# Will this change to a Trainium2 kernel pass its check?

The kernel runs 3 model parts in a row (tinystar, lstm, stablelm) on the 8 cores of one Trainium2 chip. It is written with Tile and Bass and kept as a source tree under src/, which a build step joins into one file. The check builds it, runs it in the instruction-level simulator with the race detector on, and compares the outputs with a reference. The source before the change passes.

## The change

~~~diff
--- a/src/schedule.py
+++ b/src/schedule.py
@@ -8,7 +8,7 @@
 from src.stablelm import inputs as s_inputs, load as s_load, plan as s_plan, project as s_project, qkv as s_qkv, rope, score, soft, value
 from src.stablelm.config import CHUNKS, HELD, K as K_BLOCKS, LOADS, SCORES, TURNS, VALUES
 from src.tinystar import attend, ffn, finish, load as t_load, plan as t_plan, project as t_project, qkv as t_qkv
-from src.tinystar.config import LAYERS, P, RUN
+from src.tinystar.config import LAYERS
 STAGES = ["setup"] + [f"t{i}.{s}" for i in range(LAYERS) for s in ("norm", "qkv", "attend", "proj", "up", "down")]
 STAGES += ["hand"] + [f"l{s}" for s in range(STEPS)] + ["end"]
 def all_spans():
@@ -22,7 +22,6 @@
     x_in = t_load.tokens(k)
     t_load.norms(k)
     t_load.weights(k, 0, "kv")
-    k.stream.hold(x_in[P - RUN :])
     t_load.weights(k, 0, "q")
     t_load.vectors(k)
     with k.exchange.session({f"kv{i}": k.arena.tile(f"t_kv_all{i}")[:] for i in range(LAYERS)}):
@@ -42,7 +41,6 @@
             if layer == 0:
                 for part in ("kv", "q"):
                     t_load.weights(k, 1, part)
-                s_load.weights(k)
                 l_load.input_weight(k)
             else:
                 l_load.weights(k)
@@ -53,7 +51,7 @@
             hT = t_qkv.normed(k, layer, 1)
             ffn.mlp(k, layer, hT, WARM_NORM if layer + 1 < LAYERS else 0)
             if layer == 1:
-                ahead.loads("down", None)
+                ahead.loads("down")
     return finish.rounded(k)
 def lstm(k, y0, y0T, between):
     slots = {n: flat(k.arena.tile(f"l_xT{n[1]}"), 2) for n in ("x1", "x2")}
@@ -66,23 +64,28 @@
         twice = l_start.state(k)
         l_start.own_block(k)
         between.turns("hand")
+        s_load.weights(k, "q", slots["x2"])
         states, banks = [k.arena.tile("l_state0")[:]], l_step.input_parts(k, 0)
         for s in range(STEPS):
             if s == 2:
                 l_project.step_rows(k, 1, states[2])
                 s_inputs.gather(k)
+            if s == 1:
+                s_load.weights(k, "k", states[1])
             l_step.state_part(k, s, banks, states[s])
             mine, twice = l_step.cell(k, s, banks, twice)
             states.append(l_step.spread(k, s, mine))
             between.sends(s, y0)
-            between.loads(s, slots["x3"] if s == HELD else None)
+            if s == HELD:
+                s_load.weights(k, "v", slots["x3"])
+            between.loads(s)
             if s not in (0, 2):
                 l_project.step_rows(k, s - 1, states[s])
             between.first(s)
             if s % PAIR == 1 and s + 1 < STEPS:
                 banks = l_step.input_parts(k, s + 1)
             between.then(s)
-            if s < 2:
+            if s == 0:
                 warm.products(k, WARM_EXCHANGE, 2)
         l_project.step_rows(k, STEPS - 1, states[STEPS])
         between.last()
@@ -96,9 +99,7 @@
             s_load.values(self.k, chunk - CHUNKS)
     def turn(self, chunk):
         s_load.turn(self.k, chunk, self.raw.pop(chunk))
-    def loads(self, s, arrived):
-        if arrived is not None:
-            self.k.stream.hold(arrived)
+    def loads(self, s):
         for chunk in LOADS.get(s, ()):
             self.load(chunk)
     def turns(self, s):
@@ -132,10 +133,11 @@
         self.turns(s)
         if s in SCORES:
             score.past(k, self.ps, self.qd, range(*SCORES[s]))
+        if s == 3:
+            self.p = soft.softmax(k, score.stored(k, self.ps))
         if s == 4:
-            p = soft.softmax(k, score.stored(k, self.ps))
             self.new_ps = value.new_part(k, self.qkv)
-            self.pd, self.ps = value.columns(k, p), value.start(k)
+            self.pd, self.ps = value.columns(k, self.p), value.start(k)
             self.values(s)
         if s == 5:
             s_load.out_weight(k)
--- a/src/stablelm/config.py
+++ b/src/stablelm/config.py
@@ -12,9 +12,9 @@
 CHUNK = 16
 CHUNKS = SEQS // CHUNK
 TURN = 4
-LOADS = {"down": (0, 1), 2: (2, 3, 4, 5, 6, 7), 3: (8, 9, 10, 11, 12), 4: (13, 14, 15)}
-TURNS = {"hand": (0, 1), "qkv": (2, 3, 4), 3: (5, 6), 4: (7,)}
+LOADS = {"down": (0, 1), 2: (2, 3, 4, 5, 6, 7), 3: (8, 9, 10), 4: (11, 12, 13, 14, 15)}
+TURNS = {"hand": (0, 1), "qkv": (2, 3), 3: (4, 5, 6, 7)}
 HELD = 2
-SCORES = {3: (0, 5), 4: (5, 8)}
+SCORES = {3: (0, 8)}
 VALUES = {4: (0, 4), 5: (4, 8)}
 
--- a/src/stablelm/load.py
+++ b/src/stablelm/load.py
@@ -9,10 +9,10 @@
         k.nc.sync.dma_start(out=bias[:, i * OWN_WIDTH : (i + 1) * OWN_WIDTH], in_=k.ins[f"stablelm_b_{name}"].unsqueeze(0))
     for i, name in enumerate(("cos", "sin")):
         k.nc.sync.dma_start(out=turn[:, i * ROT : (i + 1) * ROT], in_=k.ins[f"stablelm_{name}"].to_broadcast([P, ROT]))
-def weights(k):
-    tile = k.arena.tile("s_w_qkv")
-    src = lambda name: k.ins[f"stablelm_w_{name}"].rearrange("(k p) n -> p k n", p=P)
-    k.stream.load(tile, *[(tile[:, :, i * OWN_WIDTH : (i + 1) * OWN_WIDTH], src(name)) for i, name in enumerate("qkv")])
+def weights(k, name, arrived):
+    tile, at = k.arena.tile("s_w_qkv"), "qkv".index(name) * OWN_WIDTH
+    k.stream.hold(arrived)
+    k.stream.load(tile, (tile[:, :, at : at + OWN_WIDTH], k.ins[f"stablelm_w_{name}"].rearrange("(k p) n -> p k n", p=P)))
 def out_weight(k):
     tile = k.arena.tile("s_w_o")
     k.stream.load(tile, (tile[:], k.ins["stablelm_w_o"].rearrange("(k p) n -> p k n", p=P)))
--- a/src/stablelm/plan.py
+++ b/src/stablelm/plan.py
@@ -1,13 +1,13 @@
 from src.common import norm, params
 from src.common.arena import Span
 from src.common.kit import BF16, CORES, F32
-from src.stablelm.config import CHUNK, CHUNKS, HALF, HEAD, HI, K, LO, LOADS, OWN, OWN_WIDTH, P, PAST, ROT, SCORES, SEQS, TURNS
+from src.stablelm.config import CHUNK, CHUNKS, HALF, HEAD, HI, K, LO, LOADS, OWN, OWN_WIDTH, P, PAST, ROT, SEQS, TURNS
 PARAM_ROWS = 2 * K
 BANKS = {"s_params": (6,), "s_norm": (6, 7), "s_qkv": (4,), "s_qT": (6,), "s_scores": (7,), "s_soft": (4,), "s_pT": (7,), "s_new": (6,), "s_values": (4,), "s_out": (4,)}
 def spans():
     out = norm.spans("s", HALF, "l2", "l2") + params.spans("s", PARAM_ROWS, "hand", "hand", "l2")
     out += [
-        Span("s_w_qkv", [P, K, 3 * OWN_WIDTH], BF16, "t0.attend", "l2"),
+        Span("s_w_qkv", [P, K, 3 * OWN_WIDTH], BF16, "hand", "l2"),
         Span("s_w_o", [P, K, OWN_WIDTH], BF16, "l5", "l7"),
         Span("s_b_qkv", [1, 3 * OWN_WIDTH], BF16, "hand", "l2"),
         Span("s_turn", [P, 2 * ROT], BF16, "hand", "l2"),
@@ -19,11 +19,11 @@
         Span("s_q", [P, OWN_WIDTH], BF16, "l3", "l3"),
         Span("s_prod", [P, OWN_WIDTH], F32, "l3", "l3"),
         Span("s_own", [P, OWN], F32, "hand", "l4"),
-        Span("s_qd", [P, SEQS, 2, OWN], BF16, "l3", "l4"),
+        Span("s_qd", [P, SEQS, 2, OWN], BF16, "l3", "l3"),
         Span("s_new", [P, 8, OWN], F32, "l3", "l4"),
-        Span("s_sT", [P, SEQS * OWN], F32, "l4", "l4"),
-        Span("s_p", [P, LO, OWN, HI], BF16, "l4", "l4"),
-        Span("s_e", [P, OWN, LO, HI], F32, "l4", "l4"),
+        Span("s_sT", [P, SEQS * OWN], F32, "l3", "l3"),
+        Span("s_p", [P, LO, OWN, HI], BF16, "l3", "l4"),
+        Span("s_e", [P, OWN, LO, HI], F32, "l3", "l3"),
         Span("s_pd", [P, SEQS, LO, OWN], BF16, "l4", "l5"),
         Span("s_pv", [P, OWN_WIDTH], BF16, "l4", "l4"),
         Span("s_mixT", [P, 2, P], BF16, "l5", "l5"),
@@ -35,7 +35,7 @@
     stage = lambda s: {"down": "t1.down", "hand": "hand", "qkv": "l2"}.get(s, f"l{s}")
     turned = {c: stage(s) for s, chunks in TURNS.items() for c in chunks}
     come = {c: stage(s) for s, chunks in LOADS.items() for c in chunks}
-    out += [Span(f"s_k{i}", [P, CHUNK, LO * HEAD], BF16, turned[i], "l3" if i < SCORES[3][1] else "l4") for i in range(CHUNKS)]
+    out += [Span(f"s_k{i}", [P, CHUNK, LO * HEAD], BF16, turned[i], "l3") for i in range(CHUNKS)]
     out += [Span(f"s_raw{i}", [P, CHUNK, LO * HEAD], BF16, come[i], turned[i]) for i in range(CHUNKS)]
     out += [Span(f"s_v{i}", [P, CHUNK, LO * HEAD], BF16, come[CHUNKS + i], "l5") for i in range(CHUNKS)]
     return out
~~~

## Review

The diff takes the call of k.stream.hold out of Between.loads, puts one into s_load.weights and drops the hold on x_in in src/schedule.py. Where are hold and load of the stream defined, and which other places in src call them?

~~~text
$ grep -rnE 'stream\b|def hold|def load' src
src/tinystar/project.py:19:    w = [k.stream.take(f"o{layer}{half}") for half in range(2)]
src/tinystar/ffn.py:15:    up, down = ([k.stream.take(f"{n}{layer}{c}") for c in range(count)] for n, count in (("up", UPS), ("down", DOWNS)))
src/tinystar/load.py:46:    s = k.stream
src/tinystar/qkv.py:10:    w = k.stream.take(f"kv{layer}")
src/tinystar/qkv.py:20:    w = [k.stream.take(f"q{layer}{half}") for half in range(2)]
src/schedule.py:1:from src.common import consts, stream, warm
src/schedule.py:5:from src.common.stream import Stream
src/schedule.py:15:    return consts.spans("setup", "end") + warm.spans("setup", "l2") + stream.spans("setup", RING_LAST) + t_plan.spans() + l_plan.spans() + s_plan.spans()
src/schedule.py:25:    k.stream.hold(x_in[P - RUN :])
src/schedule.py:39:            k.stream.hold(every)
src/schedule.py:92:    def load(self, chunk):
src/schedule.py:99:    def loads(self, s, arrived):
src/schedule.py:101:            self.k.stream.hold(arrived)
src/schedule.py:158:    k.stream, k.exchange, k.params = Stream(k), Exchange(k), {}
src/common/kit.py:15:        self.arena = self.stream = self.exchange = self.consts = self.params = None
src/common/stream.py:14:        self.sems = [k.tc.alloc_semaphore(f"stream{i}") for i in range(DEPTH)]
src/common/stream.py:15:    def hold(self, arrived):
src/common/stream.py:17:    def load(self, tile, *parts):
src/common/stream.py:26:            behind(k, section, self.last, "stream order")
src/common/exchange.py:34:        with self.k.tc.issue_after(self.k.stream.last):
src/lstm/load.py:7:    k.stream.load(tile, *[(tile[:, :, g, :], view[:, :, g, mine, :].rearrange("p k c n -> p k (c n)")) for g in range(GATES)])
src/lstm/load.py:11:    a, s, mine = k.arena, k.stream, bass.ds(k.pid, 1)
src/build.py:158:def load(name):
src/stablelm/load.py:15:    k.stream.load(tile, *[(tile[:, :, i * OWN_WIDTH : (i + 1) * OWN_WIDTH], src(name)) for i, name in enumerate("qkv")])
src/stablelm/load.py:18:    k.stream.load(tile, (tile[:], k.ins["stablelm_w_o"].rearrange("(k p) n -> p k n", p=P)))
src/stablelm/load.py:24:    k.stream.load(raw, (raw[:], cache(k, "k", chunk)))
src/stablelm/load.py:33:    k.stream.load(tile, (tile[:], cache(k, "v", chunk)))
~~~

The grep places hold at src/common/stream.py:15, load at line 17, and a set of DEPTH semaphores at line 14; src/stablelm/load.py:15, 18, 24 and 33 use load. How does one load choose its semaphore, what does hold order, and does a load of one part behave differently from a load of three parts?

~~~text
$ cat -n src/common/stream.py | sed -n '1,70p'
1	from src.common.arena import Span
2	from src.common.kit import BF16
3	from src.common.order import behind
4	SLOTS, SLOT_ELEMS = 16, 3072
5	DEPTH = 4
6	def spans(first, last):
7	    return [Span(f"ring{i}", [128, SLOT_ELEMS], BF16, first, last[i]) for i in range(SLOTS)]
8	def corner(ap):
9	    return ap[(slice(0, 1),) * len(ap.shape)]
10	class Stream:
11	    def __init__(self, k):
12	        self.k, self.live, self.gate, self.last = k, {}, None, None
13	        self.slots = self.loads = 0
14	        self.sems = [k.tc.alloc_semaphore(f"stream{i}") for i in range(DEPTH)]
15	    def hold(self, arrived):
16	        self.gate = arrived
17	    def load(self, tile, *parts):
18	        k, sem = self.k, self.sems[self.loads % DEPTH]
19	        if self.gate is not None:
20	            k.nc.gpsimd.tensor_copy(out=corner(tile[:]), in_=corner(self.gate))
21	            self.gate = None
22	        with k.tc.tile_critical(name=f"load{self.loads}", done={(sem, 16 * len(parts)): [tile[:]]}) as section:
23	            for out, src in parts:
24	                k.nc.sync.dma_start(out=out, in_=src).then_inc(sem, 16)
25	        if self.last is not None:
26	            behind(k, section, self.last, "stream order")
27	        self.last = section
28	        self.loads += 1
29	    def ring(self, name, shape, *parts):
30	        tile = self.k.arena.fresh(f"ring{self.slots % SLOTS}", shape, BF16)
31	        self.slots += 1
32	        self.load(tile, *[(tile[:] if cut is None else tile[:, cut], src) for cut, src in parts])
33	        self.live[name] = tile
34	    def take(self, name):
35	        return self.live.pop(name)
~~~

A load takes semaphore number loads modulo 4 (src/common/stream.py:18) and counts 16 per part; after hold, GpSimd first copies the gate's corner into the corner of the whole tile (lines 19-21), which in s_w_qkv likely lies in the q columns. Line 26 orders each section but the first behind the one before it. From src/stablelm/load.py: which layouts do the stablelm loads have?

~~~text
$ cat -n src/stablelm/load.py | sed -n '1,50p'
1	from src.common.kit import U32
2	from src.common.params import Params
3	from src.stablelm.config import CHUNK, K, LO, OWN_WIDTH, P, ROT, TURN
4	def vectors(k):
5	    rows = lambda name: k.ins[f"stablelm_{name}"].rearrange("(n p) -> n p", p=P)
6	    k.params["s"] = Params(k, "s", [(n, K, [(rows(n), 0, 0)]) for n in ("g_a", "b_a")])
7	    bias, turn = k.arena.tile("s_b_qkv"), k.arena.tile("s_turn")
8	    for i, name in enumerate("qkv"):
9	        k.nc.sync.dma_start(out=bias[:, i * OWN_WIDTH : (i + 1) * OWN_WIDTH], in_=k.ins[f"stablelm_b_{name}"].unsqueeze(0))
10	    for i, name in enumerate(("cos", "sin")):
11	        k.nc.sync.dma_start(out=turn[:, i * ROT : (i + 1) * ROT], in_=k.ins[f"stablelm_{name}"].to_broadcast([P, ROT]))
12	def weights(k):
13	    tile = k.arena.tile("s_w_qkv")
14	    src = lambda name: k.ins[f"stablelm_w_{name}"].rearrange("(k p) n -> p k n", p=P)
15	    k.stream.load(tile, *[(tile[:, :, i * OWN_WIDTH : (i + 1) * OWN_WIDTH], src(name)) for i, name in enumerate("qkv")])
16	def out_weight(k):
17	    tile = k.arena.tile("s_w_o")
18	    k.stream.load(tile, (tile[:], k.ins["stablelm_w_o"].rearrange("(k p) n -> p k n", p=P)))
19	def cache(k, name, chunk):
20	    view = k.ins[f"stablelm_{name}_past"].rearrange("b h (s l) e -> (h s) b (l e)", l=LO)
21	    return view[:, chunk * CHUNK : (chunk + 1) * CHUNK, :]
22	def keys(k, chunk):
23	    raw = k.arena.tile(f"s_raw{chunk}")
24	    k.stream.load(raw, (raw[:], cache(k, "k", chunk)))
25	    return raw
26	def turn(k, chunk, raw):
27	    out = k.arena.tile(f"s_k{chunk}")
28	    for b in range(0, CHUNK, TURN):
29	        flat = lambda t: t[:, b : b + TURN, :].rearrange("p b f -> p (b f)").bitcast(U32)
30	        k.nc.vector.transpose(out=flat(out), in_=flat(raw))
31	def values(k, chunk):
32	    tile = k.arena.tile(f"s_v{chunk}")
33	    k.stream.load(tile, (tile[:], cache(k, "v", chunk)))
~~~

The stream's load issues one section per call with its own semaphore turn (src/common/stream.py:18-28). In which order do the loads, holds and steps stand in the unchanged file src/schedule.py?

~~~text
$ cat -n src/schedule.py | sed -n '14,93p'
14	def all_spans():
15	    return consts.spans("setup", "end") + warm.spans("setup", "l2") + stream.spans("setup", RING_LAST) + t_plan.spans() + l_plan.spans() + s_plan.spans()
16	RING_LAST = {i: "t1.proj" for i in range(2, 6)} | {i: "t1.up" for i in range(6, 12)} | {i: "t1.down" for i in (0, 1, 12, 13, 14, 15)}
17	WARM_NORM, WARM_EXCHANGE, WARM_INPUT = 12, 12, 24
18	def flat(tile, lead):
19	    names = " ".join("abc"[: len(tile.shape) - lead])
20	    return tile[:].rearrange(f"p r {names} -> p r ({names})") if len(tile.shape) > 3 else tile[:]
21	def tinystar(k, ahead):
22	    x_in = t_load.tokens(k)
23	    t_load.norms(k)
24	    t_load.weights(k, 0, "kv")
25	    k.stream.hold(x_in[P - RUN :])
26	    t_load.weights(k, 0, "q")
27	    t_load.vectors(k)
28	    with k.exchange.session({f"kv{i}": k.arena.tile(f"t_kv_all{i}")[:] for i in range(LAYERS)}):
29	        for layer in range(LAYERS):
30	            hT = t_qkv.normed(k, layer, 0, x_in if layer == 0 else None)
31	            if layer == 0:
32	                t_load.blanks(k)
33	            with by_hand(k, "PE"):
34	                every = t_qkv.keys_values(k, layer, hT)
35	                qz, out = t_qkv.queries(k, layer, hT)
36	                warm.products(k, WARM_EXCHANGE, 1)
37	            if layer == 0:
38	                t_load.mask(k)
39	            k.stream.hold(every)
40	            for part in ("o", "up", "down"):
41	                t_load.weights(k, layer, part)
42	            if layer == 0:
43	                for part in ("kv", "q"):
44	                    t_load.weights(k, 1, part)
45	                s_load.weights(k)
46	                l_load.input_weight(k)
47	            else:
48	                l_load.weights(k)
49	            keys, values = t_qkv.spread(k, every)
50	            mixT = attend.attend(k, qz, keys, values)
51	            out = t_project.attention_out(k, layer, mixT)
52	            warm.products(k, WARM_NORM, 0, out)
53	            hT = t_qkv.normed(k, layer, 1)
54	            ffn.mlp(k, layer, hT, WARM_NORM if layer + 1 < LAYERS else 0)
55	            if layer == 1:
56	                ahead.loads("down", None)
57	    return finish.rounded(k)
58	def lstm(k, y0, y0T, between):
59	    slots = {n: flat(k.arena.tile(f"l_xT{n[1]}"), 2) for n in ("x1", "x2")}
60	    slots |= {f"state{s}": k.arena.tile(f"l_state{s}")[:] for s in range(1, STEPS + 1)}
61	    slots |= {"x3": k.arena.tile("s_x")[:], "mixT": flat(k.arena.tile("s_mixT_all"), 2)}
62	    slots |= {"y0": finish.buffer(k), "y2": s_project.buffer(k)} | {f"y1{n}": l_project.buffer(k, n) for n in range(len(PARTS))}
63	    with k.exchange.session(slots), by_hand(k, "PE", "DVE", "ACT", "POOL"):
64	        l_start.inputs(k, y0T)
65	        warm.products(k, WARM_INPUT, 2)
66	        twice = l_start.state(k)
67	        l_start.own_block(k)
68	        between.turns("hand")
69	        states, banks = [k.arena.tile("l_state0")[:]], l_step.input_parts(k, 0)
70	        for s in range(STEPS):
71	            if s == 2:
72	                l_project.step_rows(k, 1, states[2])
73	                s_inputs.gather(k)
74	            l_step.state_part(k, s, banks, states[s])
75	            mine, twice = l_step.cell(k, s, banks, twice)
76	            states.append(l_step.spread(k, s, mine))
77	            between.sends(s, y0)
78	            between.loads(s, slots["x3"] if s == HELD else None)
79	            if s not in (0, 2):
80	                l_project.step_rows(k, s - 1, states[s])
81	            between.first(s)
82	            if s % PAIR == 1 and s + 1 < STEPS:
83	                banks = l_step.input_parts(k, s + 1)
84	            between.then(s)
85	            if s < 2:
86	                warm.products(k, WARM_EXCHANGE, 2)
87	        l_project.step_rows(k, STEPS - 1, states[STEPS])
88	        between.last()
89	class Between:
90	    def __init__(self, k):
91	        self.k, self.raw = k, {}
92	    def load(self, chunk):
93	        if chunk < CHUNKS:
~~~

The hold for k and v copies into element 0,0,0 of s_w_qkv (src/common/stream.py:9 and 20), inside the q columns that src/stablelm/load.py:15 fills, after q was loaded; src/schedule.py:61 makes the v gate s_x. Open hazards: that overwrite, Pool order under by_hand at line 63, semaphore turns, memory spans, the lost x_in hold. Who else names these tiles and gates?

~~~text
$ grep -rnE 's_w_qkv|"s_x"|l_xT|x2"|"x3"|l_state|def by_hand|def behind|HELD|gpsimd' src
src/tinystar/peak.py:20:        k.nc.gpsimd.memset(k.arena.tile(f"t_slots{i}")[:], MASKED)
src/tinystar/peak.py:21:        k.nc.gpsimd.memset(k.arena.tile(f"t_spread{i}")[:], 0.0)
src/tinystar/load.py:20:    nc.gpsimd.tensor_copy(a.tile("t_x")[:], x_in[:])
src/tinystar/load.py:36:    nc.gpsimd.iota(order[:], pattern=[[P, CHUNKS], [-1, RUN]], base=0, channel_multiplier=1, allow_small_or_imprecise_dtypes=True)
src/tinystar/load.py:37:    nc.gpsimd.tensor_scalar(out=a.tile("t_mask")[:], in0=order[:], scalar1=a.tile("t_core")[:], scalar2=MASKED, op0=ALU.is_gt, op1=ALU.mult)
src/tinystar/load.py:39:    k.nc.gpsimd.memset(k.arena.tile("t_qz")[:], 0.0)
src/tinystar/load.py:40:    k.nc.gpsimd.memset(k.arena.tile("t_values")[:], 1.0)
src/tinystar/qkv.py:39:    nc.gpsimd.tensor_copy(order(vT[HEAD:P]), src[HEAD:P])
src/schedule.py:9:from src.stablelm.config import CHUNKS, HELD, K as K_BLOCKS, LOADS, SCORES, TURNS, VALUES
src/schedule.py:59:    slots = {n: flat(k.arena.tile(f"l_xT{n[1]}"), 2) for n in ("x1", "x2")}
src/schedule.py:60:    slots |= {f"state{s}": k.arena.tile(f"l_state{s}")[:] for s in range(1, STEPS + 1)}
src/schedule.py:61:    slots |= {"x3": k.arena.tile("s_x")[:], "mixT": flat(k.arena.tile("s_mixT_all"), 2)}
src/schedule.py:69:        states, banks = [k.arena.tile("l_state0")[:]], l_step.input_parts(k, 0)
src/schedule.py:78:            between.loads(s, slots["x3"] if s == HELD else None)
src/common/norm.py:19:    nc.gpsimd.tensor_tensor(out=mom[:, 2:3], in0=mom[:, 1:2], in1=k.consts.minus_half[:], op=ALU.pow)
src/common/warm.py:7:    k.nc.gpsimd.memset(k.arena.tile("zeros")[:], 0.0)
src/common/stream.py:20:            k.nc.gpsimd.tensor_copy(out=corner(tile[:]), in_=corner(self.gate))
src/common/order.py:3:def by_hand(k, *names):
src/common/order.py:5:def behind(k, later, earlier, why):
src/common/consts.py:15:        nc.gpsimd.memset(self.ident_f32[:], 0.0)
src/common/consts.py:16:        nc.gpsimd.affine_select(out=self.ident_f32[:], in_=self.ident_f32[:], compare_op=ALU.not_equal, fill=1.0, base=0, pattern=[[-1, P]], channel_multiplier=1)
src/lstm/start.py:7:    k.exchange.gather("x2", y0T[:, 2:4].rearrange("p i k j -> p (i k j)"), "R p f -> S p R f")
src/lstm/start.py:13:        tile = a.tile("l_xT1")[:, :, i, :] if block == 0 else a.tile("l_xT2")[:, :, block - 1, i, :]
src/lstm/start.py:18:    a, mine = k.arena, bass.ds(k.nc.gpsimd.partition_id() % SOURCE_K, 1)
src/lstm/start.py:20:    k.nc.gpsimd.dma_start(out=own[:, 0], in_=a.tile("l_xT1")[:, :, mine, :].rearrange("p c k j -> p c (k j)"))
src/lstm/start.py:22:        k.nc.gpsimd.dma_start(out=own[:, 1 + i], in_=a.tile("l_xT2")[:, :, i, mine, :].rearrange("p c k j -> p c (k j)"))
src/lstm/start.py:34:    nc.vector.tensor_copy(a.tile("l_state0")[:], ps[:, 0:K, :])
src/lstm/plan.py:18:        Span("l_xT1", [P, CORES, SOURCE_K, RUN], BF16, HAND, LAST),
src/lstm/plan.py:19:        Span("l_xT2", [P, CORES, 2, SOURCE_K, RUN], BF16, HAND, LAST),
src/lstm/plan.py:25:    out += [Span(f"l_state{s}", [P, K, SEQS], BF16, HAND, used[s]) for s in range(STEPS + 1)]
src/stablelm/config.py:17:HELD = 2
src/stablelm/inputs.py:5:    every = k.exchange.gather("x3", k.arena.tile("l_next")[:])
src/stablelm/plan.py:10:        Span("s_w_qkv", [P, K, 3 * OWN_WIDTH], BF16, "t0.attend", "l2"),
src/stablelm/plan.py:14:        Span("s_x", [P, CORES, P], BF16, "hand", "l2"),
src/stablelm/load.py:13:    tile = k.arena.tile("s_w_qkv")
src/stablelm/qkv.py:6:    unit = norm.centre(k, "s", a.tile("s_x")[:].rearrange("p c f -> p (c f)"), HALF, EPS, 512)
src/stablelm/qkv.py:14:    w = k.arena.tile("s_w_qkv")
~~~

The grep answers that src/stablelm/qkv.py:14 takes s_w_qkv, s_x comes from the gather at src/stablelm/inputs.py:5, and x2 is gathered at src/lstm/start.py:7. From qkv.py:14: which columns and rows of s_w_qkv does the product read, and does element 0,0,0 enter q unscaled?

~~~text
$ cat -n src/stablelm/qkv.py | sed -n '1,60p'
1	from src.common import norm
2	from src.stablelm.config import EPS, HALF, K, KHALF, OWN_WIDTH, P
3	CUTS = ((0, 512), (512, 3 * OWN_WIDTH))
4	def normed(k):
5	    a, p = k.arena, k.params["s"]
6	    unit = norm.centre(k, "s", a.tile("s_x")[:].rearrange("p c f -> p (c f)"), HALF, EPS, 512)
7	    return norm.turned(k, "s", unit, a.tile("s_hT"), p.col("g_a"), p.col("b_a"), KHALF)
8	def start(k):
9	    ps, bias = k.arena.bank("s_qkv", [P, 3 * OWN_WIDTH]), k.arena.tile("s_b_qkv")
10	    for lo, hi in CUTS:
11	        k.nc.tensor.matmul(ps[:, lo:hi], lhsT=k.consts.ones[:], rhs=bias[:, lo:hi], start=True, stop=False)
12	    return ps
13	def products(k, ps, hT, blocks):
14	    w = k.arena.tile("s_w_qkv")
15	    for i in blocks:
16	        for lo, hi in CUTS:
17	            k.nc.tensor.matmul(ps[:, lo:hi], lhsT=hT[:, i, :], rhs=w[:, i, lo:hi], start=False, stop=i == K - 1)
18	def rows(k, ps):
19	    out = k.arena.tile("s_qkv")
20	    for lo, hi in CUTS:
21	        k.nc.vector.tensor_copy(out[:, lo:hi], ps[:, lo:hi])
22	    return out
~~~

The grep pointed to src/common/order.py lines 3 and 5 for by_hand and behind, which src/common/stream.py:26 and src/schedule.py:63 use. How does the order of instructions by hand on Pool and of load sections come about, and could a gate copy block there?

~~~text
$ cat -n src/common/order.py | sed -n '1,40p'
1	from concourse import mybir
2	ENGINES = {"PE": mybir.EngineType.PE, "DVE": mybir.EngineType.DVE, "ACT": mybir.EngineType.Activation, "POOL": mybir.EngineType.Pool, "SP": mybir.EngineType.SP}
3	def by_hand(k, *names):
4	    return k.tc.manual_schedule(engines={ENGINES[n] for n in names})
5	def behind(k, later, earlier, why):
6	    info = mybir.DependencyInfo(mybir.DependencyClass.NoSync, mybir.DependencyReason.DATA)
7	    one = lambda x: x if hasattr(x, "name") else x.ins
8	    k.tc.add_manual_dep(one(later), one(earlier).name, info, reason=why)
~~~

The grep showed the gather of x2 at src/lstm/start.py:7 and Pool work at lines 18-22 of that file, all near the new hold on x2. What stands on Pool ahead of the new gate copy, and is x2 sent before it?

~~~text
$ cat -n src/lstm/start.py | sed -n '1,40p'
1	import concourse.bass as bass
2	from src.common.kit import ALU, BF16, CORES
3	from src.lstm.config import G, GATES, K, P, SEQS, SKIP, SOURCE_K
4	from src.tinystar.config import BLOCK, RUN
5	def inputs(k, y0T):
6	    k.exchange.gather("x1", y0T[:, 1].rearrange("p k j -> p (k j)"), "R p f -> S p R f")
7	    k.exchange.gather("x2", y0T[:, 2:4].rearrange("p i k j -> p (i k j)"), "R p f -> S p R f")
8	def rows(k, i, first, count):
9	    a, out = k.arena, []
10	    while count:
11	        block, at = divmod(first, BLOCK)
12	        n = min(count, BLOCK - at)
13	        tile = a.tile("l_xT1")[:, :, i, :] if block == 0 else a.tile("l_xT2")[:, :, block - 1, i, :]
14	        out.append((tile[:, at // RUN : (at + n) // RUN, :], n))
15	        first, count = first + n, count - n
16	    return out
17	def own_block(k):
18	    a, mine = k.arena, bass.ds(k.nc.gpsimd.partition_id() % SOURCE_K, 1)
19	    own = a.tile("l_x_own")[:].rearrange("p (i c j) -> p i c j", c=CORES, j=RUN)
20	    k.nc.gpsimd.dma_start(out=own[:, 0], in_=a.tile("l_xT1")[:, :, mine, :].rearrange("p c k j -> p c (k j)"))
21	    for i in range(2):
22	        k.nc.gpsimd.dma_start(out=own[:, 1 + i], in_=a.tile("l_xT2")[:, :, i, mine, :].rearrange("p c k j -> p c (k j)"))
23	def state(k):
24	    a, nc = k.arena, k.nc
25	    ps = a.bank("l_start", [P, K + 2, SEQS], BF16)
26	    ident = k.consts.ident[:SEQS, :SEQS]
27	    nc.tensor.transpose(ps[:, K + 1, 0:GATES], a.tile("l_b_in")[:], k.consts.ident[:GATES, :GATES])
28	    bias = a.tile("l_bias")
29	    for g in range(GATES):
30	        nc.vector.tensor_scalar(out=bias[:, g : g + 1], in0=ps[:, K + 1, g : g + 1], scalar1=1.0 if g == G else 0.5, scalar2=None, op0=ALU.mult)
31	    for i in range(K):
32	        nc.tensor.transpose(ps[:, i, :], a.tile("l_h0")[:, i * P : (i + 1) * P], ident)
33	    nc.tensor.transpose(ps[:, K, :], a.tile("l_c0")[:], ident)
34	    nc.vector.tensor_copy(a.tile("l_state0")[:], ps[:, 0:K, :])
35	    cell = a.fresh("l_cell0")
36	    nc.vector.tensor_scalar(out=cell[:], in0=ps[:, K, :], scalar1=2.0, scalar2=None, op0=ALU.mult)
37	    return cell
~~~

The slots x2, state1 and x3 are handed to an exchange session at src/schedule.py:59-63, and src/common/exchange.py:34 issues after the last stream section. How does a gather start, wait and order itself against the stream's loads, and can a load held on an arrival stand ahead of the send it waits for?

~~~text
$ cat -n src/common/exchange.py | sed -n '1,75p'
1	from contextlib import contextmanager
2	from concourse.libnrt import CoreAddress, get_dma_mask_from_physical
3	from concourse.replica_groups import logical_to_physical_core_id
4	from src.common.kit import CORES
5	from src.common.order import ENGINES
6	ARMS = 128
7	GROUPS = [list(range(CORES))]
8	class Exchange:
9	    def __init__(self, k):
10	        self.k, self.cc, self.slots = k, None, {}
11	    @contextmanager
12	    def session(self, slots):
13	        with self.k.tc.collective(replica_groups=GROUPS, shared_outs=list(slots.values()), sems=len(slots)) as cc:
14	            self.cc, self.slots = cc, {n: (ap, sem) for (n, ap), sem in zip(slots.items(), cc.sems)}
15	            yield
16	        self.cc, self.slots = None, {}
17	    def gather(self, name, mine, pattern="R p f -> S p R f"):
18	        out, sem = self.slots[name]
19	        inc = self.cc.remote_dma_broadcast_einops(out, mine, remote_sem=sem, repeat=pattern)
20	        self.cc.wait_inc(sem, inc, acquire=[out])
21	        return out
22	    def to_first(self, name, mine, place):
23	        out, sem = self.slots[name]
24	        self.k.nc.scalar.dma_start(out=place(0), in_=mine)
25	        arrived = sum(bin(route(r, r)[1]).count("1") for r in range(1, CORES))
26	        for arm in self.k.tc.SwitchCoreId([ENGINES["POOL"]], n=ARMS):
27	            rank = arm.logical % CORES
28	            if rank:
29	                first, mask = route(arm.logical, rank)
30	                self.cc.remote_dma(place(rank), mine, remote_sem=sem, pid=first.pnc, routing_id=first.rid, dma_engine_mask=mask)
31	            else:
32	                self.cc.wait_inc(sem, arrived, acquire=[out])
33	    def on_first(self, store):
34	        with self.k.tc.issue_after(self.k.stream.last):
35	            for arm in self.k.tc.SwitchCoreId([ENGINES["SP"]], n=ARMS):
36	                if arm.logical % CORES == 0:
37	                    store()
38	def route(logical, rank):
39	    here, there = logical_to_physical_core_id(logical, 0), logical_to_physical_core_id(logical - rank, 0)
40	    return CoreAddress.from_physical(there), get_dma_mask_from_physical(here, there)
~~~

src/stablelm/qkv.py:17 multiplies by w[:, i, 0:512], so element 0,0,0 enters q; x2 is sent at src/lstm/start.py:7, ahead of the new copy; order.py:5-8 adds a NoSync dependency. Open: does done in tile_critical (src/common/stream.py:22) make a later Pool copy wait for the q load, and guard the semaphore turns? Line 34 of src/common/exchange.py concerns on_first.

~~~text
$ grep -rnE 'tile_critical|done=|done\b.*(sem|tile)' docs
(library or docs, not printed)
~~~

The grep in docs pointed to docs/trainium-docs/programming-models/02-tile.md lines 118-160, on critical sections and done. From src/common/stream.py:22: does done on the whole tile order a later Pool copy and a later load behind the finished load, and how are shared semaphores kept apart?

~~~text
$ cat -n docs/trainium-docs/programming-models/02-tile.md | sed -n '134,172p'
(library or docs, not printed)
~~~

02-tile.md lines 153-157 answer it: with done=, later code that depends on what the section does with a listed tile waits for that tile's value, and a section's own increments of a listed semaphore are held back until the section before has its full count there; so the Pool copy follows the q load. Open: the error's size, and the arena, which needs src/common/arena.py. Do the sizes, scales or comparison in the reference show whether one wrong q weight is visible?

~~~text
$ cat -n reference.py | sed -n '1,80p'
1	"""3 layers in a row; each one after the first takes a block of the output before it, and every output is returned.
2	1. Two Tiny-StarCoder layers in a row on a 1024-token prompt.
3	2. One LSTM over 8 steps of 96 sequences (rows are step by step).
4	3. One StableLM-2-1.6B layer, one new token for each of 128 sequences with a cache of 128: the attention half.
5	"""
6	import jax
7	import jax.numpy as jnp
8	kernel_name = 'stack_tinystar_lstm_stablelm'
9	
10	def _draw(key, shape, scale, shift):
11	    return (shift + scale * jax.random.normal(key, shape, jnp.float32)).astype(jnp.bfloat16)
12	
13	def _angles(first, count, width, base):
14	    steps = base ** (-jnp.arange(0, width, 2, dtype=jnp.float32) / width)
15	    return jnp.arange(first, first + count, dtype=jnp.float32)[:, None] * steps[None, :]
16	
17	def setup_inputs():
18	    ks = jax.random.split(jax.random.key(0), 40)
19	    return {'tinystar_x': _draw(ks[0], (1024, 768), 1.0, 0.0), 'tinystar_g_a': _draw(ks[1], (2, 768), 0.1, 1.0), 'tinystar_b_a': _draw(ks[2], (2, 768), 0.1, 0.0), 'tinystar_w_q': _draw(ks[3], (2, 768, 768), 0.04691, 0.0), 'tinystar_b_q': _draw(ks[4], (2, 768), 0.1, 0.0), 'tinystar_w_k': _draw(ks[5], (2, 768, 64), 0.04691, 0.0), 'tinystar_b_k': _draw(ks[6], (2, 64), 0.1, 0.0), 'tinystar_w_v': _draw(ks[7], (2, 768, 64), 0.036084, 0.0), 'tinystar_b_v': _draw(ks[8], (2, 64), 0.1, 0.0), 'tinystar_w_o': _draw(ks[9], (2, 768, 768), 0.072169, 0.0), 'tinystar_b_o': _draw(ks[10], (2, 768), 0.1, 0.0), 'tinystar_g_m': _draw(ks[11], (2, 768), 0.1, 1.0), 'tinystar_b_m': _draw(ks[12], (2, 768), 0.1, 0.0), 'tinystar_w_up': _draw(ks[13], (2, 768, 3072), 0.036084, 0.0), 'tinystar_b_up': _draw(ks[14], (2, 3072), 0.1, 0.0), 'tinystar_w_down': _draw(ks[15], (2, 3072, 768), 0.018042, 0.0), 'tinystar_b_down
20	
21	def _ln(v, gain, bias, eps):
22	    c = v - jnp.mean(v, axis=-1, keepdims=True)
23	    return c * jax.lax.rsqrt(jnp.mean(c * c, axis=-1, keepdims=True) + eps) * gain + bias
24	
25	def _turn_stablelm(v, cos, sin):
26	    n = cos.shape[-1]
27	    lo, hi, rest = (v[..., :n].copy(), v[..., n:2 * n].copy(), v[..., 2 * n:].copy())
28	    return jnp.concatenate([lo * cos - hi * sin, hi * cos + lo * sin, rest], axis=-1)
29	
30	def _tinystar(x, g_a, b_a, w_q, b_q, w_k, b_k, w_v, b_v, w_o, b_o, g_m, b_m, w_up, b_up, w_down, b_down):
31	    x, g_a, b_a, w_q, b_q, w_k, b_k, w_v, b_v, w_o, b_o, g_m, b_m, w_up, b_up, w_down, b_down = (a.astype(jnp.float32) for a in (x, g_a, b_a, w_q, b_q, w_k, b_k, w_v, b_v, w_o, b_o, g_m, b_m, w_up, b_up, w_down, b_down))
32	    for i in range(2):
33	        h = _ln(x, g_a[i], b_a[i], 1e-05)
34	        q = (h @ w_q[i] + b_q[i]).reshape(1024, 1, 12, 64)
35	        k = (h @ w_k[i] + b_k[i]).reshape(1024, 1, 64)
36	        val = (h @ w_v[i] + b_v[i]).reshape(1024, 1, 64)
37	        s = jnp.einsum('tkge,rke->kgtr', q, k) * 0.125
38	        gap = jnp.arange(1024)[:, None] - jnp.arange(1024)[None, :]
39	        s = jnp.where(gap >= 0, s, -jnp.inf)
40	        mix = jnp.einsum('kgtr,rke->tkge', jax.nn.softmax(s, axis=-1), val).reshape(1024, 768)
41	        y = mix @ w_o[i] + b_o[i]
42	        x = x + y
43	        h = _ln(x, g_m[i], b_m[i], 1e-05)
44	        pre = h @ w_up[i] + b_up[i]
45	        hid = jax.nn.gelu(pre, approximate=True)
46	        y = hid @ w_down[i] + b_down[i]
47	        x = x + y
48	    return x.astype(jnp.bfloat16)
49	
50	def _lstm(x, w_in, b_in, w_back, h0, c0, w_o, b_o):
51	    x, w_in, b_in, w_back, h0, c0, w_o, b_o = (a.astype(jnp.float32) for a in (x, w_in, b_in, w_back, h0, c0, w_o, b_o))
52	    drive = (x @ w_in + b_in).reshape(8, 96, 4096)
53	    state, cell, trail = (h0, c0, [])
54	    for i in range(8):
55	        gates = drive[i] + state @ w_back
56	        cell = jax.nn.sigmoid(gates[:, 1024:2048]) * cell + jax.nn.sigmoid(gates[:, :1024]) * jnp.tanh(gates[:, 2048:3072])
57	        state = jax.nn.sigmoid(gates[:, 3072:]) * jnp.tanh(cell)
58	        trail.append(state)
59	    x = x + jnp.concatenate(trail) @ w_o + b_o
60	    return x.astype(jnp.bfloat16)
61	
62	def _stablelm(x, g_a, b_a, w_q, b_q, w_k, b_k, w_v, b_v, k_past, v_past, w_o, cos, sin):
63	    x, g_a, b_a, w_q, b_q, w_k, b_k, w_v, b_v, k_past, v_past, w_o, cos, sin = (a.astype(jnp.float32) for a in (x, g_a, b_a, w_q, b_q, w_k, b_k, w_v, b_v, k_past, v_past, w_o, cos, sin))
64	    h = _ln(x, g_a, b_a, 1e-06)
65	    q = (h @ w_q + b_q).reshape(128, 32, 1, 64)
66	    k = (h @ w_k + b_k).reshape(128, 32, 64)
67	    val = (h @ w_v + b_v).reshape(128, 32, 64)
68	    q = _turn_stablelm(q, cos[:, None, None, :], sin[:, None, None, :])
69	    k = _turn_stablelm(k, cos[:, None, :], sin[:, None, :])
70	    keys = jnp.concatenate([k_past, k[:, :, None, :]], axis=2)
71	    vals = jnp.concatenate([v_past, val[:, :, None, :]], axis=2)
72	    s = jnp.einsum('bkge,bkse->bkgs', q, keys) * 0.125
73	    mix = jnp.einsum('bkgs,bkse->bkge', jax.nn.softmax(s, axis=-1), vals).reshape(128, 2048)
74	    y = mix @ w_o
75	    x = x + y
76	    return x.astype(jnp.bfloat16)
77	
78	def reference(tinystar_x, tinystar_g_a, tinystar_b_a, tinystar_w_q, tinystar_b_q, tinystar_w_k, tinystar_b_k, tinystar_w_v, tinystar_b_v, tinystar_w_o, tinystar_b_o, tinystar_g_m, tinystar_b_m, tinystar_w_up, tinystar_b_up, tinystar_w_down, tinystar_b_down, lstm_w_in, lstm_b_in, lstm_w_back, lstm_h0, lstm_c0, lstm_w_o, lstm_b_o, stablelm_g_a, stablelm_b_a, stablelm_w_q, stablelm_b_q, stablelm_w_k, stablelm_b_k, stablelm_w_v, stablelm_b_v, stablelm_k_past, stablelm_v_past, stablelm_w_o, stablelm_cos, stablelm_sin):
79	    y0 = _tinystar(tinystar_x, tinystar_g_a, tinystar_b_a, tinystar_w_q, tinystar_b_q, tinystar_w_k, tinystar_b_k, tinystar_w_v, tinystar_b_v, tinystar_w_o, tinystar_b_o, tinystar_g_m, tinystar_b_m, tinystar_w_up, tinystar_b_up, tinystar_w_down, tinystar_b_down)
80	    y1 = _lstm(jnp.concatenate([y0[256:, :], y0[256:, :256]], axis=1), lstm_w_in, lstm_b_in, lstm_w_back, lstm_h0, lstm_c0, lstm_w_o, lstm_b_o)
~~~

reference.py lines 63-76 showed q entering scores times 0.125, then softmax, mix, w_o and a residual sum; those lines gave no tolerance, so the error's visibility stays likely. The arena was not read, so memory stays open too. Does the check report wrong values from the overwritten q weight?

## Verdict

1. The change splits one load of s_w_qkv into q, k and v loads, each behind hold.
2. Before, src/stablelm/load.py:15 wrote all three parts in one section; any gate copy came before the DMAs that replaced its element.
3. Now src/common/stream.py:20 copies the gate's corner into element 0,0,0 of the whole tile. That lies in the q columns. The k gate (states[1]) and the v gate (s_x) overwrite it after the q load, and the k and v DMAs write other columns.
4. 02-tile.md:153 makes the copies wait for the q load, so this is no race. src/stablelm/qkv.py:17 then multiplies by that element, which holds the corner of s_x. One q column per core is wrong, and reference.py:65-76 carries it through the softmax to the output. This weighs most: wrong values.
5. Semaphores: three loads take three turns of four (stream.py:18); 02-tile.md:157 holds a section's own increments of a semaphore listed in done= back until the section before has its full count on it. This hazard is closed.
6. Deadlock: x2 is gathered in src/lstm/start.py:7, called at src/schedule.py:64, ahead of the new copy; states[1] and s_x are gathered before their holds in traced order. Likely none; the lowering was not read.
7. Open: arena placement with the moved spans, bank order of the earlier softmax, and the tolerance. The dropped x_in hold likely affects timing alone. These are weighed below step 4.

Forecast: wrong values.

## The check

~~~text
tile_stack_tinystar_lstm_stablelm.py: 40 modules, 1297 lines
Relative error of output 0 in the simulator: 4.514e-03
Relative error of output 1 in the simulator: 4.790e-03
Relative error of output 2 in the simulator: 2.191e-02
E   AssertionError: relative error 2.191286e-02 > 2e-2 in output 2
E   assert 0.02191286009428159 < 0.02
1 failed
~~~

## Finding the cause

The check reports output 2 with relative error 2.191e-02 against 2e-2, which fits the overwritten q weight. From stream.py:17-24, the gate copy could target the first part's own output instead of the tile. Which first parts do the Tiny-StarCoder ring loads, held at src/schedule.py's hold(every), pass there?

~~~text
$ cat -n src/tinystar/load.py | sed -n '42,75p'
42	def weights(k, layer, part):
43	    w = lambda name: k.ins[f"tinystar_w_{name}"][layer]
44	    by_k = lambda ap: ap.rearrange("(k p) n -> p k n", p=P)
45	    by_p = lambda ap: ap.rearrange("(p k) n -> p k n", p=P)
46	    s = k.stream
47	    if part == "kv":
48	        s.ring(f"kv{layer}", [P, 2, KW, HEAD], (0, by_p(w("k"))), (1, by_p(w("v"))))
49	    if part in ("q", "o"):
50	        view = (by_p if part == "q" else by_k)(w(part))
51	        for half in range(2):
52	            s.ring(f"{part}{layer}{half}", [P, KW // 2, WIDTH], (None, view[:, half * KW // 2 : (half + 1) * KW // 2, :]))
53	    if part == "up":
54	        for i in range(HIDDEN // UP_COLS):
55	            s.ring(f"up{layer}{i}", [P, KW, UP_COLS], (None, by_p(w("up"))[:, :, i * UP_COLS : (i + 1) * UP_COLS]))
56	    if part == "down":
57	        for i in range(KH // DOWN_ROWS):
58	            s.ring(f"down{layer}{i}", [P, DOWN_ROWS, WIDTH], (None, by_k(w("down"))[:, i * DOWN_ROWS : (i + 1) * DOWN_ROWS, :]))
~~~

src/tinystar/load.py:48-58 passes whole tiles or, for kv, the cut at index 0 as first part, so the corner of the first part is the corner of the tile there and nothing changes for those loads. Does taking the corner from the first part's output bring output 2 back under 2e-2?

The check names output 2 with relative error 2.191e-02 above 2e-2; outputs 0 and 1 are under 5e-3. src/common/stream.py:20 copies the gate's corner into element 0,0,0 of the whole tile, relying on the load that follows to overwrite it. The change splits s_w_qkv into three loads that share the tile. The q load, first, fills columns 0 to OWN_WIDTH. The k load's copy then puts the corner of states[1] into the q columns and the v load's copy puts the corner of s_x there; their DMAs write other columns, so nothing restores the q weight. src/stablelm/qkv.py:17 multiplies by it. The hold in the new weights(k, name, arrived) of src/stablelm/load.py, with the whole tile given to load, set it off.

~~~diff
--- a/src/common/stream.py
+++ b/src/common/stream.py
@@ -17,7 +17,7 @@
     def load(self, tile, *parts):
         k, sem = self.k, self.sems[self.loads % DEPTH]
         if self.gate is not None:
-            k.nc.gpsimd.tensor_copy(out=corner(tile[:]), in_=corner(self.gate))
+            k.nc.gpsimd.tensor_copy(out=corner(parts[0][0]), in_=corner(self.gate))
             self.gate = None
         with k.tc.tile_critical(name=f"load{self.loads}", done={(sem, 16 * len(parts)): [tile[:]]}) as section:
             for out, src in parts:
~~~

The copy now lands in columns that the same load's first DMA overwrites, so the q, k and v weights are all intact and each DMA waits for its gate. The kernel likely passes, with output 2 at an error well under 2e-2.

~~~text
tile_stack_tinystar_lstm_stablelm.py: 40 modules, 1297 lines
Relative error of output 0 in the simulator: 4.514e-03
Relative error of output 1 in the simulator: 4.790e-03
Relative error of output 2 in the simulator: 5.901e-03
1 passed
~~~

## Why

In the changed kernel, each `hold` makes the next `load` in `src/common/stream.py` copy the gate's corner into the first element of the whole tile. With `s_w_qkv` filled by three loads, the copies for k and v, traced after the q load, went into the q columns, while the k and v DMAs write other columns. The matmul in `src/stablelm/qkv.py` reads that element as a q weight. Output 2 failed at 2.191e-02 against 2e-2; with only the copy's target moved to the first part of its own load, it passed at 5.901e-03. The runs do not separate the k copy from the v copy, nor the overwrite from any change in when their DMAs start.

In these runs, output 2 passed where a DMA of each held load rewrote the element that the gate copy had written, and failed where the k and v loads left it.

Read before the verdict: src/common/stream.py:1-70, src/stablelm/load.py:1-50, src/schedule.py:14-93, src/stablelm/qkv.py:1-60, src/common/order.py:1-40, src/lstm/start.py:1-40, src/common/exchange.py:1-75, docs/trainium-docs/programming-models/02-tile.md:134-172, reference.py:1-80.
